# Will this change to a Trainium2 kernel pass its check?

The kernel runs 3 model parts in a row (electra, cnx2, lstm) on the 8 cores of one Trainium2 chip. It is written with Tile and Bass and kept as a source tree under src/, which a build step joins into one file. The check builds it, runs it in the instruction-level simulator with the race detector on, and compares the outputs with a reference. The source before the change passes.

## The change

~~~diff
--- a/src/cnx2/layer.py
+++ b/src/cnx2/layer.py
@@ -2,10 +2,10 @@
 from src.common.exchange import Mail
 from src.electra import leave
 def run(env, s, loads):
-    h_mail, y_mail = ([Mail(env, f"c_{n}{h}") for h in range(2)] for n in "hy")
-    z_mail = Mail(env, "c_z")
-    def load(n, mail):
-        env.stream.issue(s, [loads.pop(0) for _ in range(min(n, len(loads)))], gate=(mail.arrived, mail.arrived.n))
+    h_mail, y_mail = ([Mail(env, f"c_{n}{h}", renew=h == 1) for h in range(2)] for n in "hy")
+    z_mail = Mail(env, "c_z", renew=True)
+    def load(mail):
+        env.stream.issue(s, loads.pop(0), gate=(mail.sent, mail.sent.n))
     s.meet(env.nc.scalar, env.nc.vector)
     for b in range(2):
         conv.norm(env, s, conv.conv(env, s, b, lambda k: k % 4 if b == 0 else k))
@@ -16,13 +16,13 @@
         prepare.fold_up(env, s, b)
         if b == 0:
             prepare.diagonals(env, s, 1, 0, 2)
-        load(2 if b == 0 else 5, h_mail[1])
+        load(h_mail[1])
         if b == 1:
             s.need(env.nc.gpsimd, "c_hall1")
             leave.share(env, s)
         ffn.up(env, s, b)
         response.share(env, s, b, z_mail)
-        load(2 if b == 0 else 4, z_mail)
+        load(z_mail)
         if b == 0:
             prepare.diagonals(env, s, 1, 2, 4)
         response.scale(env, s)
@@ -30,7 +30,8 @@
         if b == 0:
             prepare.diagonals(env, s, 1, 4, 7)
         finish.add(env, s, b == 1)
-        load(4 if b == 0 else 0, y_mail[1])
+        if b == 0:
+            load(y_mail[1])
     for h in range(2):
         s.need(env.nc.gpsimd, f"c_y1{h}")
         m = h_mail[h].send(env, env.arena["y1all"][:, h, :, :], env.arena["c_y1"][:, h, :], "repeat", "R p f -> S p R f")
--- a/src/common/exchange.py
+++ b/src/common/exchange.py
@@ -1,18 +1,26 @@
 from src.common.lines import Line
 ARRIVED = 16
 class Mail:
-    def __init__(self, env, name):
+    def __init__(self, env, name, renew=False):
+        self.name, self.renew, self.outs = name, renew, []
         self.arrived = Line(env.tc, f"{name}_in", ARRIVED, fresh=True)
-        self.sent = Line(env.tc, f"{name}_out", env.nc.gpsimd.remote_dma_broadcast_local_sem_inc)
-        env.transfers += [self.arrived, self.sent]
+        env.transfers.append(self.arrived)
+        self.own(env)
+    def own(self, env):
+        self.sent = Line(env.tc, f"{self.name}_out{len(self.outs) or ''}", env.nc.gpsimd.remote_dma_broadcast_local_sem_inc)
+        self.outs.append(self.sent)
+        env.transfers.append(self.sent)
     def send(self, env, dst, src, kind, pattern, **sizes):
+        if self.renew and self.sent.n:
+            self.own(env)
         env.nc.gpsimd.remote_dma_broadcast_einops(dst, src, self.arrived.sem, self.sent.sem, sizes=sizes or None, **{kind: pattern})
         self.arrived.n += ARRIVED
         self.sent.n += self.sent.step
         return self.arrived.n
     def close(self, s, dst, src):
         s.done(self.arrived, self.arrived.n, *dst)
-        s.done(self.sent, self.sent.n, *src)
+        for sent in self.outs:
+            s.done(sent, sent.n, *src)
 def hello(env, s):
     a, mail = env.arena, Mail(env, "hello")
     s.need(env.nc.gpsimd, "half")
--- a/src/electra/attend.py
+++ b/src/electra/attend.py
@@ -85,6 +85,7 @@
     b = mail.send(env, a["e_mixR"][:, :, WIN:KEEP], windows(mix[:], A_AT, A_ROWS, 8, A_ROWS), "rearrange", "R e S t -> S e R t")
     tables.warm(env, s, Act.Sqrt)
     s.note("e_mixR", (mail.arrived, b))
+    s.note("e_mix_sent", (mail.sent, mail.sent.n))
     mail.close(s, ["e_mixR"], ["e_mixT"])
     s.done(pe, pe.n, "e_qT", "e_kT", "e_v", "e_p", "e_pT")
     s.done(dve, dve.n, "e_max", "e_sum", "e_bv32", "e_mixT")
--- a/src/electra/layer.py
+++ b/src/electra/layer.py
@@ -1,22 +1,21 @@
 from src.cnx2 import prepare as cnx2
 from src.electra import attend, ffn, leave, loads, qkv, rows
 from src.lstm import prepare as lstm
-def run(env, s, behind_mix, by_act, by_pool):
+def run(env, s, behind_mix, by_pool):
     issue, groups = env.stream.issue, env.stream.issue_groups
     env.stream.hold(env.nc.sync, "e_wv")
     issue(s, loads.second(env))
     env.read_core_index("sp")
     qkv.run(env, s)
     attend.run(env, s)
-    issue(s, loads.third(env) + behind_mix(), gate=s.board["e_mixR"][0])
-    env.read_core_index("act")
+    issue(s, loads.w_down(env, 1) + behind_mix(), gate=s.board["e_mix_sent"][0])
     rows.between(env, s)
+    groups(s, env.nc.gpsimd, by_pool(0))
     marks = rows.mix_out(env, s)
     hid = ffn.up(env, s, marks)
-    groups(s, env.nc.scalar, by_act())
     cnx2.cols(env, s, 1, (2, 0))
     lstm.initial(env, s, (2, 1))
-    groups(s, env.nc.gpsimd, by_pool())
+    groups(s, env.nc.gpsimd, by_pool(1))
     cnx2.diagonals(env, s, 0, 3, 7)
     leave.turn(env, s, ffn.down(env, s, hid))
 
--- a/src/electra/loads.py
+++ b/src/electra/loads.py
@@ -19,13 +19,13 @@
     a, ins = env.arena, env.ins
     up = ins["electra_w_up"].rearrange("(k p) c -> p k c", p=128)
     return [Load("e_wo", a["e_wo"][:], ins["electra_w_o"].rearrange("(h e) d -> e h d", e=64)),
-            *[Load("e_wup", a["e_wup"][:, :, 512 * g:512 * g + 512], up[:, :, 512 * g:512 * g + 512]) for g in range(4)]]
+            *[Load("e_wup", a["e_wup"][:, :, 512 * g:512 * g + 512], up[:, :, 512 * g:512 * g + 512]) for g in range(4)], *w_down(env, 0)]
 def residual(env):
     x, res, pid = env.ins["electra_x"], env.arena["e_res"], env.pid["pool"]
     return [Load("e_res", res[0:WIN - HALO, :], x[bass.ds(pid * B_ROWS + 253, WIN - HALO), :]),
             Load("e_res", res[WIN - HALO:WIN, :], x[bass.ds((pid * B_ROWS + 304) % 640, HALO), :]),
             Load("e_res", res[WIN:KEEP, :], x[bass.ds(pid * A_ROWS, A_ROWS), :])]
-def third(env):
-    a, down = env.arena, env.ins["electra_w_down"].rearrange("(k p) c -> p k c", p=128)
-    return [Load("e_wdown", a["e_wdown"][:, :, 256 * h:256 * h + 256], down[:, :, 256 * h:256 * h + 256]) for h in range(2)]
+def w_down(env, half):
+    a, down, cols = env.arena, env.ins["electra_w_down"].rearrange("(k p) c -> p k c", p=128), slice(256 * half, 256 * half + 256)
+    return [Load("e_wdown", a["e_wdown"][:, :, cols], down[:, :, cols])]
 
--- a/src/lstm/layer.py
+++ b/src/lstm/layer.py
@@ -13,17 +13,15 @@
 TAIL = ["2.project", "2.share_x", "1.up2", "1.down", "2.stats", "x 1.share_parts", "2.turn", "2.up", "2.down",
         "2.share_parts", "1.total", "1.share_out", "2.total", "2.share_out"]
 SENDS = ("share_x", "share_parts", "share_out")
-LOADS = (3, 2, 2, 1, 1)
 def run(env, s, loads):
     mails = {n: Mail(env, f"l_{n}") for n in ("x", "p0", "p1", "o0", "o1", "o2")}
     posts, rec = [Post(env, s, g, mails["x"], mails[f"p{g % 2}"], mails[f"o{g}"]) for g in range(3)], Recurrence(env, s)
-    env.stream.issue(s, [loads.pop(0) for _ in range(6)], gate=s.board["y1all1"][0])
     tables.warm(env, s, Act.Sigmoid)
     rows.gather(env, s)
     for i in range(STEPS):
         step(env, s, rec, posts, i)
-        if i < len(LOADS):
-            env.stream.issue(s, [loads.pop(0) for _ in range(min(LOADS[i], len(loads)))], gate=(rec.mails[i % 2].arrived, rec.arrived[i + 1]))
+        if loads:
+            env.stream.issue(s, loads.pop(0), gate=(rec.mails[i % 2].sent, rec.mails[i % 2].sent.n))
         if i == 8:
             rec.mails[0].arrived.hold(env.nc.sync, rec.arrived[9])
     assert not loads
--- a/src/lstm/recur.py
+++ b/src/lstm/recur.py
@@ -7,7 +7,7 @@
 G = 4 * V
 class Recurrence:
     def __init__(self, env, s):
-        self.env, self.s, self.mails = env, s, [Mail(env, f"l_h{i}") for i in range(2)]
+        self.env, self.s, self.mails = env, s, [Mail(env, f"l_h{i}", renew=True) for i in range(2)]
         self.arrived, self.updated = {}, {}
     def bank(self, i):
         return self.env.arena.banks[0][:, i % 2, 0:G]
--- a/src/schedule.py
+++ b/src/schedule.py
@@ -25,9 +25,11 @@
     with section(env, "main") as s:
         start(env, s)
         thin = lambda queue, a, b: lloads.w_back(env, queue)[a:b]
-        electra.run(env, s, lambda: cloads.weights(env, 0) + cloads.weights(env, 1) + thin("sp", 0, 24) + lloads.initial(env),
-                    lambda: thin("act", 24, 30), lambda: thin("pool", 30, 48))
-        pauses = lloads.w_in(env) + lloads.mlp_small(env) + lloads.mlp(env)
+        electra.run(env, s, lambda: cloads.weights(env, 0)[0:1] + thin("sp", 0, 24) + lloads.initial(env),
+                    lambda i: thin("pool", *((24, 34), (34, 48))[i]))
+        w_in, mlp = lloads.w_in(env), lloads.mlp(env)
+        pauses = [cloads.weights(env, 0)[1:] + cloads.weights(env, 1)[0:1] + w_in[0:2], cloads.weights(env, 1)[1:] + w_in[2:4],
+                  w_in[4:8] + lloads.mlp_small(env) + mlp[0:6], mlp[6:12], mlp[12:17], mlp[17:18], mlp[18:19]]
         cnx2.run(env, s, pauses)
         posts = lstm.run(env, s, pauses)
         banks = [b[:] for b in env.arena.banks]
~~~

## Review

The diff gates weight loads on the sent count of a Mail instead of its arrived count, and adds sent lines through own(). What do Line, its fresh flag, its count and its hold do in src/common/lines.py, which src/common/exchange.py imports?

~~~text
$ cat -n src/common/lines.py | sed -n '1,80p'
1	from contextlib import contextmanager
2	class Line:
3	    def __init__(self, tc, name, step=1, fresh=False):
4	        self.sem, self.step, self.n, self.name = tc.alloc_semaphore(name, fresh=fresh), step, 0, name
5	    def __call__(self, inst):
6	        inst.then_inc(self.sem, self.step)
7	        self.n += self.step
8	        return self.n
9	    def hold(self, engine, mark):
10	        engine.wait_ge(self.sem, mark)
11	class Section:
12	    def __init__(self, env, done):
13	        self.env, self.done_at, self.board, self.credit = env, done, {}, {}
14	        self.pe, self.act, self.dve, self.pool = env.lines
15	    def done(self, line, mark, *names):
16	        whole = [self.env.arena[n][:] if isinstance(n, str) else self.env.arena.pair_of(n) for n in names]
17	        self.done_at.setdefault((line.sem, mark), []).extend(whole)
18	    def close_lines(self):
19	        for line in (*self.env.lines, *self.env.transfers):
20	            if line.n:
21	                self.done_at.setdefault((line.sem, line.n), [])
22	    def note(self, name, *marks):
23	        self.board[name] = marks
24	    def need(self, engine, *names):
25	        for name in names:
26	            for line, mark in self.board[name]:
27	                line.hold(engine, mark)
28	    def meet(self, *engines):
29	        for engine in engines:
30	            for line in self.env.lines:
31	                line.hold(engine, line.n)
32	    def give(self, bank, line, mark):
33	        self.credit[bank] = (line, mark)
34	    def take(self, bank):
35	        if bank in self.credit:
36	            line, mark = self.credit.pop(bank)
37	            line.hold(self.env.nc.tensor, mark)
38	        return self.env.arena.banks[bank[0]][:, bank[1], :]
39	@contextmanager
40	def section(env, name):
41	    done = {}
42	    with env.tc.tile_critical(name=name, done=done):
43	        sec = Section(env, done)
44	        yield sec
45	        sec.close_lines()
~~~

Line counts in Python and hold is a plain wait_ge on the semaphore; close_lines puts a final mark for each counted line in env.transfers. What fresh does was not shown. Where are the gate of issue, the Mail objects, their sent and arrived lines, and the diff's board names used across src/?

~~~text
$ grep -rnE 'gate|Mail\(|\.sent\b|\.arrived\b|transfers|e_mixR|mails\[' src
src/electra/layer.py:11:    issue(s, loads.third(env) + behind_mix(), gate=s.board["e_mixR"][0])
src/electra/rows.py:36:    s.need(nc.tensor, "e_mixR")
src/electra/rows.py:40:            mm = nc.tensor.matmul(ps, lhsT=a["e_mixR"][:, h, :], rhs=a["e_wo"][:, h, HALF * half:HALF * half + HALF], start=h == 0, stop=h == HEADS - 1)
src/electra/rows.py:42:    s.done(pe, pe.n, "e_mixR", "e_wo")
src/electra/plan.py:14:    ("e_mixT", (64, 648), BF16), ("e_mixR", (64, HEADS, KEEP), BF16), ("e_x1", (KEEP, D), F32), ("e_bias", (KEEP, D), F32), ("e_mv", (KEEP, 8), F32),
src/electra/leave.py:30:    a, mail = env.arena, Mail(env, "e_y0")
src/electra/attend.py:13:    mail = Mail(env, "e_mix")
src/electra/attend.py:25:        peaked[n] = dve(nc.vector.tensor_reduce(out=a["e_max"][:, n:n + 1], in_=a.banks[n % 2][:, :, 0:320], axis=mybir.AxisListType.XY, op=Op.max, negate=True))
src/electra/attend.py:83:            mail.send(env, a["e_mixR"][:, :, 0:WIN], windows(mix[:], 0, B_ROWS, 8, WIN), "rearrange", "R e S t -> S e R t")
src/electra/attend.py:85:    b = mail.send(env, a["e_mixR"][:, :, WIN:KEEP], windows(mix[:], A_AT, A_ROWS, 8, A_ROWS), "rearrange", "R e S t -> S e R t")
src/electra/attend.py:87:    s.note("e_mixR", (mail.arrived, b))
src/electra/attend.py:88:    mail.close(s, ["e_mixR"], ["e_mixT"])
src/cnx2/layer.py:5:    h_mail, y_mail = ([Mail(env, f"c_{n}{h}") for h in range(2)] for n in "hy")
src/cnx2/layer.py:6:    z_mail = Mail(env, "c_z")
src/cnx2/layer.py:8:        env.stream.issue(s, [loads.pop(0) for _ in range(min(n, len(loads)))], gate=(mail.arrived, mail.arrived.n))
src/cnx2/layer.py:37:        s.note(f"y1all{h}", (h_mail[h].arrived, m))
src/cnx2/response.py:9:    s.note("c_sizes", (mail.arrived, mail.send(env, a["c_sizes"][:], a["c_ssq"][:, 0:MT], "repeat", "R p f -> S p R f")))
src/cnx2/conv.py:66:        m = mails[h].send(env, env.arena[f"c_hall{h}"][:], env.arena[f"c_h{h}"][:], "repeat", "R p f -> S p R f")
src/cnx2/conv.py:67:        s.note(f"c_hall{h}", (mails[h].arrived, m))
src/cnx2/ffn.py:49:        mail[0].sent.hold(e, mail[0].sent.n)
src/cnx2/ffn.py:50:        mail[1].sent.hold(e, mail[1].sent.n)
src/cnx2/ffn.py:69:            s.note(f"c_recv{h}", (mail[h].arrived, arrived))
src/common/lines.py:19:        for line in (*self.env.lines, *self.env.transfers):
src/common/stream.py:10:    def issue(self, s, loads, gate=None):
src/common/stream.py:12:        if gate and loads:
src/common/stream.py:13:            gate[0].hold(eng, gate[1])
src/common/env.py:10:        self.transfers = []
src/common/exchange.py:5:        self.arrived = Line(env.tc, f"{name}_in", ARRIVED, fresh=True)
src/common/exchange.py:6:        self.sent = Line(env.tc, f"{name}_out", env.nc.gpsimd.remote_dma_broadcast_local_sem_inc)
src/common/exchange.py:7:        env.transfers += [self.arrived, self.sent]
src/common/exchange.py:9:        env.nc.gpsimd.remote_dma_broadcast_einops(dst, src, self.arrived.sem, self.sent.sem, sizes=sizes or None, **{kind: pattern})
src/common/exchange.py:10:        self.arrived.n += ARRIVED
src/common/exchange.py:11:        self.sent.n += self.sent.step
src/common/exchange.py:12:        return self.arrived.n
src/common/exchange.py:14:        s.done(self.arrived, self.arrived.n, *dst)
src/common/exchange.py:15:        s.done(self.sent, self.sent.n, *src)
src/common/exchange.py:17:    a, mail = env.arena, Mail(env, "hello")
src/lstm/recur.py:10:        self.env, self.s, self.mails = env, s, [Mail(env, f"l_h{i}") for i in range(2)]
src/lstm/recur.py:11:        self.arrived, self.updated = {}, {}
src/lstm/recur.py:14:    def gates(self, i, lhs, w, slots, start=False, stop=False):
(73 lines in all)
~~~

Lines src/cnx2/ffn.py:49-50 wait on the current sent of the two y mails, and src/lstm/recur.py:10 makes two of the mails that the diff renews; the output stopped at 40 of 73 lines. In src/lstm/recur.py, what waits stand before the next overwrite of a tile that a send reads, and on which sent line?

~~~text
$ cat -n src/lstm/recur.py | sed -n '1,72p'
1	from concourse import mybir
2	from concourse.alu_op_type import AluOpType as Op
3	from src.common.arena import BF16
4	from src.common.exchange import Mail
5	from src.lstm.config import BATCH, CT, SLOTS, V, XK, weight_slot
6	Act = mybir.ActivationFunctionType
7	G = 4 * V
8	class Recurrence:
9	    def __init__(self, env, s):
10	        self.env, self.s, self.mails = env, s, [Mail(env, f"l_h{i}") for i in range(2)]
11	        self.arrived, self.updated = {}, {}
12	    def bank(self, i):
13	        return self.env.arena.banks[0][:, i % 2, 0:G]
14	    def gates(self, i, lhs, w, slots, start=False, stop=False):
15	        ps = self.bank(i)
16	        for c in slots:
17	            for j in range(CT):
18	                mm = self.env.nc.tensor.matmul(ps[BATCH * j:BATCH * j + BATCH, :].rearrange("p (g v) -> p g v", g=4), lhsT=lhs(c),
19	                                               rhs=w(c)[:, :, V * j:V * j + V], start=start and c == 0, stop=stop and c == slots[-1])
20	        return mm
21	    def bias(self, i):
22	        a = self.env.arena
23	        self.s.take((0, i % 2))
24	        return self.gates(i, lambda c: a["part"][:], lambda c: a["l_bin"][:], [0], start=True)
25	    def gates_x(self, i, slots, stop=False):
26	        a = self.env.arena
27	        return self.gates(i, lambda c: a["y1t"][:, c % XK, BATCH * i:BATCH * i + BATCH], lambda c: a["l_win"][:, c, :, :], slots, stop=stop)
28	    def gates_h(self, i, stop=True):
29	        a, nc = self.env.arena, self.env.nc
30	        if i in self.arrived:
31	            self.mails[(i - 1) % 2].arrived.hold(nc.tensor, self.arrived[i])
32	        mm = self.gates(i, lambda c: a["l_hT"][:, i, BATCH * c:BATCH * c + BATCH], lambda c: a["l_wback"][:, weight_slot(c), :, :], range(SLOTS), stop=stop)
33	        self.ready = self.s.pe(mm) if stop else None
34	    def cell(self, i):
35	        s, nc, a = self.s, self.env.nc, self.env.arena
36	        ps, gc, m2 = self.bank(i), a["l_gc"], a["l_m"]
37	        iff, o = a["l_if"][:, i % 2, :], a["l_o"][:, i % 2, :]
38	        s.pe.hold(nc.scalar, self.ready)
39	        s.act(nc.scalar.activation(gc[:, 0:V], ps[:, 2 * V:3 * V], Act.Tanh))
40	        m = s.act(nc.scalar.activation(iff, ps[:, 0:2 * V], Act.Sigmoid))
41	        s.act.hold(nc.vector, m)
42	        p = s.dve(nc.vector.tensor_tensor(out=m2[:], in0=iff, in1=gc[:], op=Op.mult))
43	        s.give((0, i % 2), s.act, s.act(nc.scalar.activation(o, ps[:, 3 * V:4 * V], Act.Sigmoid)))
44	        s.dve.hold(nc.vector, p)
45	        u = s.dve(nc.vector.tensor_tensor(out=gc[:, V:2 * V], in0=m2[:, 0:V], in1=m2[:, V:2 * V], op=Op.add))
46	        s.dve.hold(nc.scalar, u)
47	        t = s.act(nc.scalar.activation(a["l_tc"][:], gc[:, V:2 * V], Act.Tanh))
48	        s.act.hold(nc.vector, t)
49	        self.updated[i] = s.dve(nc.vector.tensor_tensor(out=a["l_h"][:], in0=o, in1=a["l_tc"][:], op=Op.mult))
50	    def share(self, i):
51	        env, s, nc, a = self.env, self.s, self.env.nc, self.env.arena
52	        pt, hs, mail = s.take((1, i % 2)).bitcast(BF16)[0:V, 0:128], a["l_hs"][:, i % 2, :], self.mails[i % 2]
53	        s.dve.hold(nc.tensor, self.updated[i])
54	        m = s.pe(nc.tensor.transpose(pt, a["l_h"][:], a["ident"][:]))
55	        s.pe.hold(nc.vector, m)
56	        mail.sent.hold(nc.vector, mail.sent.n)
57	        m = s.dve(nc.vector.tensor_copy(out=hs, in_=pt))
58	        s.give((1, i % 2), s.dve, m)
59	        s.dve.hold(nc.gpsimd, m)
60	        dst = a["l_hT"][:, i + 1, :].rearrange("p (k f) -> p k f", k=3)
61	        self.arrived[i + 1] = mail.send(env, dst, hs, "repeat", "R (k q) f -> S (q R) k f", k=3, q=16)
62	    def close(self):
63	        s = self.s
64	        s.done(s.pe, s.pe.n, "l_hT", "l_wback", "l_win", "y1t", "l_bin", "part", "l_h")
65	        s.done(s.act, s.act.n, "l_if", "l_o", "l_gc", "l_tc")
66	        s.done(s.dve, s.dve.n, "l_if", "l_o", "l_gc", "l_m", "l_tc", "l_h", "l_hs")
67	        for mail in self.mails:
68	            mail.close(s, ["l_hT"], ["l_hs"])
~~~

The grep over src showed holds on sent in src/cnx2/ffn.py:49-50. In which order do these holds, the writes of the sent tile and the sends of the y mails stand, and which number does each hold take once half 1 is renewed?

~~~text
$ cat -n src/cnx2/ffn.py | sed -n '20,79p'
20	        return mm
21	    s.need(nc.tensor, "c_hall0")
22	    part(0, 0)
23	    part(1, 0)
24	    s.need(nc.tensor, "c_hall1")
25	    marks = [pe(part(0, 1)), pe(part(1, 1))]
26	    part(2, 0)
27	    marks.append(pe(part(2, 1)))
28	    for m in range(MT):
29	        pe.hold(nc.scalar, marks[m])
30	        g = act(nc.scalar.activation(a["c_hid"][:, m, :], ps[m], Act.Gelu_apprx_tanh, bias=a[f"c_bup{b}"][:, m:m + 1]))
31	        s.give(UP[m], act, g)
32	        act.hold(nc.vector, g)
33	        q = dve(nc.vector.scalar_tensor_tensor(out=a["c_junk"][:, m, :], in0=a["c_hid"][:, m, :], scalar=1.0, in1=a["c_hid"][:, m, :], op0=Op.mult, op1=Op.mult, accum_out=a["c_ssq"][:, m:m + 1]))
34	    s.note("c_ssq", (dve, q))
35	    s.note("c_hid", (act, g))
36	    s.done(pe, pe.n, "c_hall0", "c_hall1", f"c_wup{b}")
37	    s.done(act, g, f"c_bup{b}")
38	    s.done(dve, dve.n, "c_junk", "c_ssq")
39	def down(env, s, b, mail):
40	    nc, a, pe, act, dve = env.nc, env.arena, s.pe, s.act, s.dve
41	    ps = [s.take((k // 2, k % 2)) for k in range(KT)]
42	    w, evac, ls = a[f"c_wdown{b}"], [], a[f"c_col{b}"][:, COL["ls"]:COL["ls"] + KT]
43	    env.stream.hold(nc.tensor, f"c_wdown{b}")
44	    s.need(nc.tensor, "c_hid_0")
45	    for k in range(KT):
46	        nc.tensor.matmul(ps[k][:, PAD:PAD + POS], lhsT=w[:, 0, 128 * k:128 * k + 128], rhs=a["c_hid"][:, 0, :], start=True, stop=False)
47	    s.need(nc.tensor, "c_hid_1", "c_hid_2")
48	    for e in (nc.scalar, nc.vector):
49	        mail[0].sent.hold(e, mail[0].sent.n)
50	        mail[1].sent.hold(e, mail[1].sent.n)
51	    for k in range(KT):
52	        for m in (1, 2):
53	            mm = nc.tensor.matmul(ps[k][:, PAD:PAD + POS], lhsT=w[:, m, 128 * k:128 * k + 128], rhs=a["c_hid"][:, m, :], start=False, stop=m == 2)
54	        mark = pe(mm)
55	        src = windows(ps[k], 0, OWN, 8, WIN)
56	        dst = a["c_send"][:, k // HK, :, :].rearrange("p s (k t) -> p s k t", k=HK)[:, :, k % HK, :]
57	        if k % 2 == 0:
58	            pe.hold(nc.scalar, mark)
59	            evac.append((act, act(nc.scalar.activation(dst, src, Act.Copy, scale=ls[:, k:k + 1]))))
60	        else:
61	            pe.hold(nc.vector, mark)
62	            evac.append((dve, dve(nc.vector.tensor_scalar_mul(dst, src, ls[:, k:k + 1]))))
63	        s.give((k // 2, k % 2), *evac[k])
64	        if k % HK == HK - 1:
65	            h = k // HK
66	            for line, m in evac[-2:]:
67	                line.hold(nc.gpsimd, m)
68	            arrived = mail[h].send(env, a["c_recv"][:, h, :, :], a["c_send"][:, h, :, :].rearrange("p s f -> p (s f)"), "rearrange", "R p (S f) -> S p R f")
69	            s.note(f"c_recv{h}", (mail[h].arrived, arrived))
70	    s.done(pe, pe.n, f"c_wdown{b}", "c_hid")
71	    s.done(act, act.n, "c_send", f"c_col{b}")
72	    s.done(dve, dve.n, "c_send", f"c_col{b}")
~~~

In src/lstm/recur.py:56 vector waits on the current sent before copying into the l_hs slot, and src/cnx2/ffn.py:49-50 hold scalar and vector before c_send is rewritten, so both lookups follow renewal. Extra sent lines are made through own(): how does the library allocate and limit semaphores?

~~~text
$ grep -rnE 'def alloc_semaphore|fresh|free_semaphore|out of semaphores|num_semaphores|NUM_SEM' lib/concourse
(library or docs, not printed)
~~~

src/common/stream.py:10-13 places the gate hold on an engine. Which engine does issue choose, and which semaphores and counts do loads use?

~~~text
$ cat -n src/common/stream.py | sed -n '1,70p'
1	RING = 16
2	LOADED = 16
3	class Load:
4	    def __init__(self, name, dst, src):
5	        self.name, self.dst, self.src = name, dst, src
6	class Stream:
7	    def __init__(self, env):
8	        self.env, self.at, self.own, self.here = env, 0, 0, {}
9	        self.ring = [env.tc.alloc_semaphore(f"load{i}") for i in range(RING)]
10	    def issue(self, s, loads, gate=None):
11	        eng = self.env.nc.sync
12	        if gate and loads:
13	            gate[0].hold(eng, gate[1])
14	        for load in loads:
15	            slot, turn = self.at % RING, self.at // RING
16	            self.at += 1
17	            if turn:
18	                eng.wait_ge(self.ring[slot], LOADED * turn)
19	            self.start(s, eng, load, self.ring[slot], LOADED * (turn + 1))
20	    def issue_groups(self, s, eng, *groups):
21	        for group in groups:
22	            self.own += 1
23	            sem = self.env.tc.alloc_semaphore(f"own{self.own}")
24	            for load in group:
25	                self.start(s, eng, load, sem, LOADED * len(group))
26	    def start(self, s, eng, load, sem, count):
27	        eng.dma_start(out=load.dst, in_=load.src).then_inc(sem, LOADED)
28	        self.here.setdefault(load.name, []).append((sem, count))
29	        s.done_at.setdefault((sem, count), []).append(self.env.arena[load.name][:])
30	    def hold(self, engine, *names, first=None):
31	        for name in names:
32	            last = {sem.num: (sem, count) for sem, count in self.here[name][:first]}
33	            for sem, count in last.values():
34	                engine.wait_ge(sem, count)
~~~

The grep showed src/cnx2/conv.py:66 sending c_h{h} and noting c_hall{h}, a mail that the diff renews for half 1. Which engine rewrites c_h{h} in the second block, and on which waits does that rewrite stand?

~~~text
$ cat -n src/cnx2/conv.py | sed -n '22,75p'
22	    mean, std, rstd = a["c_mean"], a["c_std"], a["c_rstd"]
23	    us = [a.banks[0][:, h, PAD:PAD + HALF].rearrange("p (k t) -> p k t", k=HK) for h in range(2)]
24	    half = lambda name, h: a[name][:, HK * h:HK * h + HK, :]
25	    pe.hold(nc.scalar, conved[0])
26	    copied = [(act, act(nc.scalar.activation(half("c_u", 0), us[0], Act.Copy)))]
27	    pe.hold(nc.vector, conved[1])
28	    copied.append((dve, dve(nc.vector.tensor_copy(out=half("c_u", 1), in_=us[1]))))
29	    total = s.take((2, 1))[:, PAD:PAD + OWN]
30	    for h in range(2):
31	        copied[h][0].hold(nc.tensor, copied[h][1])
32	        for k in range(HK * h, HK * h + HK):
33	            mm = nc.tensor.matmul(total, lhsT=a["ones"][:], rhs=a["c_u"][:, k, :], start=k == 0, stop=k == KT - 1)
34	    m = pe(mm)
35	    pe.hold(nc.vector, m)
36	    m = dve(nc.vector.tensor_scalar(out=mean[:], in0=total, scalar1=1.0 / CH, scalar2=None, op0=Op.mult))
37	    s.give((2, 1), dve, m)
38	    dve.hold(nc.vector, m)
39	    squares = s.take((2, 0))[:, PAD:PAD + OWN]
40	    act.hold(nc.vector, copied[0][1])
41	    for h in range(2):
42	        m = dve(nc.vector.tensor_tensor(out=half("c_c", h), in0=us[h], in1=repeat(mean[:], HK), op=Op.subtract))
43	        s.give((0, h), dve, m)
44	        dve.hold(nc.scalar, m)
45	        m = act(nc.scalar.activation(half("c_sq", h), half("c_c", h), Act.Square))
46	        act.hold(nc.tensor, m)
47	        for k in range(HK * h, HK * h + HK):
48	            mm = nc.tensor.matmul(squares, lhsT=a["ones"][:], rhs=a["c_sq"][:, k, :], start=k == 0, stop=k == KT - 1)
49	    m = pe(mm)
50	    pe.hold(nc.scalar, m)
51	    m = act(nc.scalar.activation(std[:], squares, Act.Sqrt, scale=1.0 / CH, bias=a["eps6"][:]))
52	    s.give((2, 0), act, m)
53	    act.hold(nc.vector, m)
54	    m = dve(nc.vector.reciprocal(rstd[:], std[:]))
55	    dve.hold(nc.vector, m)
56	    for h in range(2):
57	        out = a[f"c_h{h}"][:].rearrange("p (k t) -> p k t", k=HK)
58	        s.note(f"c_h{h}", (dve, dve(nc.vector.tensor_tensor(out=out, in0=half("c_c", h), in1=repeat(rstd[:], HK), op=Op.mult))))
59	    tables.warm(env, s, Act.Gelu_apprx_tanh)
60	    s.done(pe, pe.n, "c_u", "c_sq")
61	    s.done(act, act.n, "c_u", "c_sq", "c_c", "c_std")
62	    s.done(dve, dve.n, "c_u", "c_mean", "c_c", "c_std", "c_rstd", "c_h0", "c_h1")
63	def share(env, s, mails):
64	    for h in range(2):
65	        s.need(env.nc.gpsimd, f"c_h{h}")
66	        m = mails[h].send(env, env.arena[f"c_hall{h}"][:], env.arena[f"c_h{h}"][:], "repeat", "R p f -> S p R f")
67	        s.note(f"c_hall{h}", (mails[h].arrived, m))
~~~

The grep showed src/cnx2/response.py:9 sending c_ssq into c_sizes on the z mail, which the diff renews. What stands before the next write of c_ssq and the next send into c_sizes, and who waits on that mail?

~~~text
$ cat -n src/cnx2/response.py | sed -n '1,45p'
1	from concourse import mybir
2	from concourse.alu_op_type import AluOpType as Op
3	from src.cnx2.config import COL, GRN_EPS, MT
4	from src.common import tables
5	Act = mybir.ActivationFunctionType
6	def share(env, s, b, mail):
7	    nc, a = env.nc, env.arena
8	    s.need(nc.gpsimd, "c_ssq")
9	    s.note("c_sizes", (mail.arrived, mail.send(env, a["c_sizes"][:], a["c_ssq"][:, 0:MT], "repeat", "R p f -> S p R f")))
10	    tables.warm(env, s, Act.Sqrt)
11	    s.need(nc.scalar, "c_ssq", "tiny")
12	    m = s.act(nc.scalar.activation(a["c_size"][:], a["c_ssq"][:, 0:MT], Act.Sqrt, bias=a["tiny"][:]))
13	    s.act.hold(nc.gpsimd, m)
14	    gs = s.pool(nc.gpsimd.tensor_tensor(out=a["c_gs"][:, 0:MT], in0=a["c_size"][:], in1=a[f"c_col{b}"][:, COL["grn"]:COL["grn"] + MT], op=Op.mult))
15	    s.note("c_gs", (s.pool, gs))
16	    s.done(s.act, m, "c_size", "c_ssq", "tiny")
17	    s.done(s.pool, gs, "c_gs", "c_size", f"c_col{b}")
18	def scale(env, s):
19	    nc, a, pe, act, dve = env.nc, env.arena, s.pe, s.act, s.dve
20	    bank, den, sc, hid = s.take((3, 1)), a["c_den"], a["c_scale"], a["c_hid"]
21	    dve.hold(nc.tensor, dve.n)
22	    s.need(nc.scalar, "c_sizes")
23	    m = act(nc.scalar.activation(a["c_sizes"][:], a["c_sizes"][:], Act.Sqrt, bias=a["tiny"][:]))
24	    act.hold(nc.tensor, m)
25	    m = pe(nc.tensor.matmul(bank[:, 0:24], lhsT=a["mean32"][:], rhs=a["c_sizes"][:].rearrange("p r m -> p (r m)"), start=True, stop=True))
26	    pe.hold(nc.vector, m)
27	    m = dve(nc.vector.tensor_scalar(out=a["c_junk2"][:], in0=bank[:, 0:24], scalar1=1.0, scalar2=GRN_EPS, op0=Op.mult, op1=Op.add, accum_out=den[:, 0:1]))
28	    s.give((3, 1), dve, m)
29	    dve.hold(nc.vector, m)
30	    m = dve(nc.vector.reciprocal(den[:, 1:2], den[:, 0:1]))
31	    dve.hold(nc.vector, m)
32	    s.need(nc.vector, "c_gs", "c_hid")
33	    m = dve(nc.vector.tensor_scalar(out=sc[:, 0:MT], in0=a["c_gs"][:, 0:MT], scalar1=den[:, 1:2], scalar2=1.0, op0=Op.mult, op1=Op.add))
34	    dve.hold(nc.vector, m)
35	    dve.hold(nc.scalar, m)
36	    s.note("c_hid_0", (dve, dve(nc.vector.tensor_scalar_mul(hid[:, 0, :], hid[:, 0, :], sc[:, 0:1]))))
37	    s.note("c_hid_1", (act, act(nc.scalar.activation(hid[:, 1, :], hid[:, 1, :], Act.Copy, scale=sc[:, 1:2]))))
38	    s.note("c_hid_2", (dve, dve(nc.vector.tensor_scalar_mul(hid[:, 2, :], hid[:, 2, :], sc[:, 2:3]))))
39	    s.done(pe, pe.n, "c_sizes", "mean32")
40	    s.done(act, act.n, "c_hid", "c_scale", "c_sizes")
41	    s.done(dve, dve.n, "c_hid", "c_junk2", "c_den", "c_gs", "c_scale")
~~~

src/cnx2/response.py:9 sends c_ssq on the z mail and src/common/stream.py:11-19 issues on sync with waits on reused ring slots. Open hazards: loads now issued behind sent, overwriting tiles still read; semaphore ids; missing load holds. Where are the load tiles placed?

~~~text
$ grep -rnE '"(l_w[a-z_0-9]*|l_m[a-z_0-9]*|l_b[a-z0-9]*|e_wdown|c_w[a-z]*[01]?)", \(|over=|under|after=|^(PLAN|TILES|MAP)|def (weights|mlp|mlp_small|w_in|w_back|initial)|Arena\(|OFFSET|^[A-Z_]+ = .*(place|arena)|at\(|overlay|alias' src
src/electra/config.py:6:TILES = ROWS // 128
src/electra/plan.py:5:    ("e_wup", (128, 4, 2048), BF16), ("e_wdown", (128, 16, D), BF16),
src/cnx2/conv.py:42:        m = dve(nc.vector.tensor_tensor(out=half("c_c", h), in0=us[h], in1=repeat(mean[:], HK), op=Op.subtract))
src/cnx2/conv.py:58:        s.note(f"c_h{h}", (dve, dve(nc.vector.tensor_tensor(out=out, in0=half("c_c", h), in1=repeat(rstd[:], HK), op=Op.mult))))
src/cnx2/prepare.py:14:        m = s.dve(nc.vector.tensor_tensor(out=a[f"c_diag{b}"][:, KT * j:KT * j + KT, :], in0=repeat(a["ident"][:], KT),
src/cnx2/loads.py:7:def weights(env, b):
src/common/arena.py:19:            t = self.nc.alloc_sbuf_tensor_at(name, list(shape), dtype, offset=self.base + start)
src/common/constants.py:3:PLAN = [
src/common/env.py:8:        self.arena = Arena(tc.nc)
src/common/views.py:8:def repeat(ap, count):
src/lstm/layer.py:9:PLAN = {
src/lstm/plan.py:3:RECUR = [("l_win", (128, SLOTS, 4, UNITS), BF16), ("l_wback", (128, SLOTS, 4, UNITS), BF16)]
src/lstm/plan.py:4:MLP = [("l_wmup", (128, SLOTS, MID), BF16), ("l_wmdown", (128, 3, H), BF16), ("l_wo", (128, SLOTS, UNITS), BF16)]
src/lstm/plan.py:6:    ("l_bin", (128, 4, UNITS), BF16), ("l_bo", (128, UNITS), BF16), ("l_bmd", (128, UNITS), BF16), ("l_stage", (27, 128), BF16),
src/lstm/plan.py:7:    ("l_col", (128, 27), F32), ("l_colb", (128, 27), BF16), ("l_bmup", (128, 3), F32),
src/lstm/plan.py:11:    ("l_if", (128, 2, 2 * V), F32), ("l_o", (128, 2, V), F32), ("l_gc", (128, 2 * V), F32), ("l_m", (128, 2 * V), F32), ("l_tc", (128, V), F32),
src/lstm/plan.py:19:    ("l_st", (128, 6), F32), ("l_stall", (128, 2, 8, 6), F32), ("l_mv", (128, 2, 8), F32), ("l_nx", (128, H), BF16),
src/lstm/prepare.py:4:def initial(env, s, bank):
src/lstm/prepare.py:23:def mlp_bias(env, s):
src/lstm/prepare.py:29:    s.note("l_bmup", (s.dve, m))
src/lstm/prepare.py:31:def mlp_gain(env, s, ks):
src/lstm/prepare.py:33:    s.note("l_wmup", (s.dve, m))
src/lstm/loads.py:9:def initial(env):
src/lstm/loads.py:12:def w_in(env):
src/lstm/loads.py:15:def w_back(env, queue="sp"):
src/lstm/loads.py:18:def mlp_small(env):
src/lstm/loads.py:23:def mlp(env):
src/build.py:1:"""Joins the modules under src/ into the graded kernel file: python src/build.py [output file].
src/build.py:192:    out, where = ['"""Built by src/build.py from the modules under src/: edit those."""', "from __future__ import annotations"], []
~~~

The grep showed shapes and src/common/arena.py:19, which allocates at base plus start, but not the placements. How does src/common/arena.py assign start and overlap?

~~~text
$ cat -n src/common/arena.py | sed -n '1,70p'
1	from concourse import mybir
2	BF16, F32 = mybir.dt.bfloat16, mybir.dt.float32
3	SIZE = {BF16: 2, F32: 4}
4	TOTAL = 212736
5	def nbytes(shape, dtype):
6	    n = SIZE[dtype]
7	    for s in shape[1:]:
8	        n *= s
9	    return -(-n // 32) * 32
10	class Arena:
11	    def __init__(self, nc):
12	        self.nc = nc
13	        self.base = -(-nc.sbuf_base // 64) * 64
14	        nc.alloc_sbuf_tensor("arena", [128, TOTAL], mybir.dt.uint8)
15	        self.at = {}
16	        self.banks = [nc.alloc_psum_tensor(f"pair{i}", [128, 2, 512], F32) for i in range(4)]
17	    def stack(self, start, plan):
18	        for name, shape, dtype in plan:
19	            t = self.nc.alloc_sbuf_tensor_at(name, list(shape), dtype, offset=self.base + start)
20	            self.at[name] = t
21	            start += nbytes(shape, dtype)
22	        assert start <= TOTAL, (plan[-1][0], start)
23	        return start
24	    def __getitem__(self, name):
25	        return self.at[name]
26	    def pair_of(self, ap):
27	        return next(b for b in self.banks if b.name == ap.tensor.name)[:]
~~~

src/common/arena.py:17-23 stacks each plan from a start offset and moves nothing, so sharing depends on the starts. src/schedule.py, which the diff changes, runs the section "main"; do its lines place the stacks so that the l_ weight tiles share bytes with the e_ or c_ tiles?

~~~text
$ cat -n src/schedule.py | sed -n '1,60p'
1	from src.cnx2 import layer as cnx2
2	from src.cnx2 import loads as cloads
3	from src.common import columns, constants, exchange
4	from src.common.lines import section
5	from src.common.map import place
6	from src.electra import layer as electra
7	from src.electra import leave
8	from src.electra import loads as eloads
9	from src.lstm import layer as lstm
10	from src.lstm import loads as lloads
11	from src.lstm import rows as lrows
12	def start(env, s):
13	    nc, groups = env.nc, env.stream.issue_groups
14	    x, small = eloads.first(env)
15	    env.stream.issue(s, x)
16	    groups(s, nc.scalar, small[0:2], small[2:3], small[3:])
17	    constants.build(env, s, 3072)
18	    exchange.hello(env, s)
19	    env.read_core_index("pool")
20	    groups(s, nc.gpsimd, eloads.residual(env), eloads.rows(env), columns.loads(env, "e_stage", eloads.vectors(env)),
21	           cloads.small(env, 0), cloads.small(env, 1), lloads.state(env))
22	def run(env):
23	    place(env.arena)
24	    constants.identity(env)
25	    with section(env, "main") as s:
26	        start(env, s)
27	        thin = lambda queue, a, b: lloads.w_back(env, queue)[a:b]
28	        electra.run(env, s, lambda: cloads.weights(env, 0) + cloads.weights(env, 1) + thin("sp", 0, 24) + lloads.initial(env),
29	                    lambda: thin("act", 24, 30), lambda: thin("pool", 30, 48))
30	        pauses = lloads.w_in(env) + lloads.mlp_small(env) + lloads.mlp(env)
31	        cnx2.run(env, s, pauses)
32	        posts = lstm.run(env, s, pauses)
33	        banks = [b[:] for b in env.arena.banks]
34	        for line in (s.pe, s.act, s.dve):
35	            s.done(line, line.n, *banks)
36	    leave.store(env)
37	    lrows.store(env)
38	    for p in posts:
39	        p.store()
~~~

src/schedule.py:23 places the whole map by place(env.arena) from src/common/map.py, but the offsets are not in the lines read. What are the stack calls, their starts and the plans with sizes across src/, so that bytes shared by the load targets can be worked through?

~~~text
$ grep -rnE 'stack\(|"[ecl]_[^"]*", \([0-9A-Z(]|^(SLOTS|MID|UNITS|STEPS|KEEP|H|CT|XK|V|KT|MT|CH|D), |^(SLOTS|MID|UNITS|STEPS|KEEP|H) =|range\(.*Load\(' src
src/electra/config.py:5:KEEP = WIN + A_ROWS
src/electra/plan.py:4:    ("e_wqk", (128, 4, 128), BF16), ("e_wv", (128, 4, 64), BF16), ("e_wo", (64, HEADS, D), BF16),
src/electra/plan.py:5:    ("e_wup", (128, 4, 2048), BF16), ("e_wdown", (128, 16, D), BF16),
src/electra/plan.py:6:    ("e_brow", (128, 2048), BF16),
src/electra/plan.py:9:    ("e_bqk", (128, 1), BF16), ("e_bqk32", (128, 1), F32), ("e_bv", (64, 1), BF16), ("e_bv32", (64, 1), F32),
src/electra/plan.py:10:    ("e_vec", (KEEP, 6, D), BF16),
src/electra/plan.py:11:    ("e_res", (KEEP, D), BF16), ("e_stage", (16, 128), BF16), ("col_a", (128, 16), F32),
src/electra/plan.py:14:    ("e_mixT", (64, 648), BF16), ("e_mixR", (64, HEADS, KEEP), BF16), ("e_x1", (KEEP, D), F32), ("e_bias", (KEEP, D), F32), ("e_mv", (KEEP, 8), F32),
src/electra/plan.py:17:    ("e_x", (128, 5, D), BF16), ("e_xT", (128, 4, 640), BF16), ("e_qT", (64, 640), BF16), ("e_kT", (64, 640), BF16),
src/electra/plan.py:18:    ("e_v", (128, 5, E), BF16), ("e_p", (128, 2, 640), BF16), ("e_pT", (128, 2, 5, 128), BF16), ("e_max", (128, 8), F32), ("e_sum", (128, 8), F32),
src/electra/plan.py:21:    ("e_t", (KEEP, D), F32), ("e_stats", (KEEP, 24), F32), ("e_nx", (KEEP, D), BF16),
src/electra/plan.py:22:    ("e_nT", (128, 4, KEEP), BF16), ("e_hid", (128, 16, KEEP), BF16),
src/electra/plan.py:24:KEPT = [("e_y0", (KEEP, D), BF16), ("e_y0all", (KEEP, HEADS, D), BF16)]
src/cnx2/config.py:4:KT, MT = CH // 128, 3
src/cnx2/plan.py:7:SHARED = [("c_xb", (128, KT, WIN), BF16)]
src/cnx2/plan.py:9:    ("c_x", (128, KT, WIN), F32), ("c_u", (128, KT, OWN), BF16), ("c_sq", (128, KT, OWN), BF16), ("c_c", (128, KT, OWN), F32),
src/cnx2/plan.py:10:    ("c_mean", (128, OWN), F32), ("c_std", (128, OWN), F32), ("c_rstd", (128, OWN), F32),
src/cnx2/plan.py:11:    ("c_h0", (128, HK * OWN), BF16), ("c_h1", (128, HK * OWN), BF16), ("c_hid", (128, MT, POS), BF16), ("c_junk", (128, MT, POS), BF16),
src/cnx2/plan.py:12:    ("c_ssq", (128, 4), F32), ("c_size", (128, 3), F32), ("c_sizes", (128, 8, 3), F32), ("c_gs", (128, 4), F32), ("c_den", (128, 4), F32),
src/cnx2/plan.py:13:    ("c_scale", (128, 4), F32), ("c_junk2", (128, 24), F32),
src/cnx2/plan.py:14:    ("c_send", (128, 2, 8, HK * WIN), BF16), ("c_recv", (128, 2, 8, HK * WIN), BF16),
src/cnx2/plan.py:16:MAIL = [("c_hall0", (128, 8, HK * OWN), BF16), ("c_hall1", (128, 8, HK * OWN), BF16)]
src/cnx2/plan.py:17:KEPT = [("c_y1", (128, 2, HK * OWN), BF16), ("y1all", (128, 2, 8, HK * OWN), BF16), ("y1t", (128, KT, POS), BF16)]
src/common/arena.py:17:    def stack(self, start, plan):
src/common/map.py:7:    small = a.stack(0, constants.PLAN + cnx2.CONSTS + cnx2.SHARED + lstm.CONSTS)
src/common/map.py:8:    weights = a.stack(small, electra.WEIGHTS)
src/common/map.py:9:    assert a.stack(small, lstm.MLP + lstm.POST_ROWS) <= weights
src/common/map.py:10:    kept = a.stack(weights, electra.KEPT + cnx2.MAIL + cnx2.KEPT)
src/common/map.py:11:    state = a.stack(kept, lstm.STATE)
src/common/map.py:12:    bridge = a.stack(state, electra.CONSTS + electra.BRIDGE)
src/common/map.py:13:    work = max(a.stack(bridge, electra.FRONT), a.stack(bridge, electra.BACK), a.stack(state, cnx2.WORK))
src/common/map.py:14:    cweights = a.stack(work, cnx2.WEIGHTS)
src/common/map.py:15:    assert a.stack(work, lstm.POST) <= cweights
src/common/map.py:16:    end = a.stack(cweights, lstm.RECUR + lstm.STORED)
src/lstm/config.py:1:STEPS, BATCH, H = 12, 32, 1536
src/lstm/config.py:2:UNITS, CT, V = 192, 4, 48
src/lstm/config.py:3:SLOTS = 12
src/lstm/config.py:5:MID = 384
src/lstm/plan.py:3:RECUR = [("l_win", (128, SLOTS, 4, UNITS), BF16), ("l_wback", (128, SLOTS, 4, UNITS), BF16)]
src/lstm/plan.py:4:MLP = [("l_wmup", (128, SLOTS, MID), BF16), ("l_wmdown", (128, 3, H), BF16), ("l_wo", (128, SLOTS, UNITS), BF16)]
(51 lines in all)
~~~

The maps show that lstm.MLP shares bytes with electra.WEIGHTS alone, while cnx2.WEIGHTS shares bytes with lstm.POST and the RECUR plan begins at cweights. The semaphore limit, pid["act"] and the holds of the late weights in lines not read stay open. Does the changed kernel pass the check with these weighed as likely harmless?

## Verdict

1. The change gates weight loads on sent instead of arrived, moves loads earlier or later, and gives each send of some mails its own sent line.
2. Count hazard: sync now waits on sent before later sends. Before, src/common/exchange.py:9-11 raised one line for every send; renewal moves a later send to a new semaphore. The e_mix gate takes the total after the second send. The holds at src/cnx2/ffn.py:49-50 and src/lstm/recur.py:56 read the current line before the next send renews it, so they still guard c_send and l_hs. The changed close lists all of outs.
3. Memory, weighing most: src/common/map.py:8-9 puts lstm.MLP over electra.WEIGHTS. The first MLP piece goes out behind the y send of block 0. ffn.py:58-68 orders that send after scalar and vector, and these after tensor marks, which follow the Electra matmuls in order. Map lines 14-16 put RECUR past cnx2.WEIGHTS, so the early w_in loads overwrite nothing there.
4. c_h1 and c_ssq had no sent wait before their rewrite in conv.py:58 and ffn.py:33, and the change removes none on those engines.
5. Blocking: each sync gate follows its send in program order, and ring reuse at stream.py:17-18 keeps its order.
6. Open: semaphore supply for the added lines, other uses of pid["act"], the targets of mlp_small, and holds on late pieces. They are likely harmless.

Forecast: passes.

## The check

~~~text
tile_stack_electra_cnx2_lstm.py: 41 modules, 1546 lines
Relative error of output 0 in the simulator: 4.167e-03
Relative error of output 1 in the simulator: 5.171e-03
Relative error of output 2 in the simulator: 6.084e-03
1 passed
~~~

## What the pass rests on

The check passed, so the open items did no harm. The choice that may weigh most is renewal, since src/cnx2/response.py:9 sends z twice with no wait on sent on gpsimd. Which lines in lib/concourse state when the race detector reports a wait that different increments can meet?

~~~text
$ grep -rnE 'SemaphoreRace|[Ss]emaphore race|different increments' lib/concourse
(library or docs, not printed)
~~~

The grep pointed to lib/concourse/race_detector.pyi line 42 as the class and showed no rule for its raising. Do the lines around it state which waits and increments the detector holds unordered?

~~~text
$ cat -n lib/concourse/race_detector.pyi | sed -n '1,80p'
(library or docs, not printed)
~~~

The stub names SemaphoreRace as a race but states no rule for it, so that question stays open. The z mail is sent twice, and its first sent mark is now waited on by sync. Does the kernel fail when the renewal of the z mail alone is taken away?

renew=True on c_z gives the second send of c_ssq its own sent semaphore. Without it both sends raise one semaphore, and sync waits on it for the first mark in src/cnx2/layer.py. That wait is not ordered before the second send: the loads behind it feed c_wdown1, which ffn.down holds after response.share has sent. No gpsimd wait on sent stands in response.share, so the increments are likely unordered as well. The race detector should report a semaphore race on c_z_out.

~~~diff
--- a/src/cnx2/layer.py
+++ b/src/cnx2/layer.py
@@ -3,7 +3,7 @@
 from src.electra import leave
 def run(env, s, loads):
     h_mail, y_mail = ([Mail(env, f"c_{n}{h}", renew=h == 1) for h in range(2)] for n in "hy")
-    z_mail = Mail(env, "c_z", renew=True)
+    z_mail = Mail(env, "c_z")
     def load(mail):
         env.stream.issue(s, loads.pop(0), gate=(mail.sent, mail.sent.n))
     s.meet(env.nc.scalar, env.nc.vector)
~~~

The build should accept the kernel, and the run should stop with SemaphoreRace on c_z_out, naming the wait on sync for the first mark and an increment of the second z send that is not ordered with it.

~~~text
tile_stack_electra_cnx2_lstm.py: 41 modules, 1546 lines
E   concourse.bass_interp.WorkerRaceCondition: Worker process crashed during simulation: 1 (exit code 1), 2 (exit code 1), 3 (exit code 1), 4 (exit code 1), 5 (exit code 1), 6 (exit code 1), 7 (exit code 1), 8 (exit code 1)
E   Worker 1 raised bass_rust.SemaphoreRace: Pool (I-1483) increments semaphore 145 from 16 to 32 and is not ordered after SP (I-1169)'s wait for it >= 16, which can be met by Pool (I-1160) (incremented it to 16) and also by this update: on hardware the wait may pass after either.
E   (The other workers' errors are in this exception's `raised`, and on stderr.)
1 failed
~~~

## Why

The change makes sync wait on the z mail's sent semaphore before it issues loads in src/cnx2/layer.py. With renew=True, the second z send, from src/cnx2/response.py:9, raises a semaphore of its own, and the check passed. Taking renew off c_z alone gave a SemaphoreRace: Pool's increment from 16 to 32 was not ordered after SP's wait for at least 16, which either update could meet. That isolates the z renewal; the runs do not isolate the other renewals or the moved loads.

Across these versions, two z sends on one sent semaphore held while the load gate used arrived, and failed once sync waited on the first sent mark with the second increment unordered after that wait; the sent gate held with a semaphore for each z send.

Read before the verdict: src/common/lines.py:1-80, src/lstm/recur.py:1-72, src/cnx2/ffn.py:20-79, src/common/stream.py:1-70, src/cnx2/conv.py:22-75, src/cnx2/response.py:1-45, src/common/arena.py:1-70, src/schedule.py:1-60.
